# Will this change to a Trainium2 kernel pass its check?

The kernel runs 3 model parts in a row (t5enc, olmod, granited) on the 8 cores of one Trainium2 chip. It is written with Tile and Bass and kept as a source tree under src/, which a build step joins into one file. The check builds it, runs it in the instruction-level simulator with the race detector on, and compares the outputs with a reference. The source before the change passes.

## The change

~~~diff
--- a/src/common/memory.py
+++ b/src/common/memory.py
@@ -25,6 +25,10 @@
     "olmod transposes": (5, 6, 7),
     "olmod projections": (4, 3),
     "olmod": (0, 1, 2, 3, 4),
+    "olmod late transposes": (4, 5),
+    "olmod late": (0, 1, 2, 3),
+    "t5enc late": (7, 6),
+    "olmod mlp": (6, 0, 1, 2, 3),
     "granited keys": (5, 6, 7, 4),
     "granited": (0, 1, 2, 3),
 }
--- a/src/granited/config.py
+++ b/src/granited/config.py
@@ -11,7 +11,7 @@
 LANES = {0: 6}
 PIECE = 1024
 O_BEHIND = (4, 0, 0)
-HOLDS = {8: 4, 14: 5, 33: 6, 38: 7, 48: 8, 54: 9, 71: 10, 76: 11, 88: 12, 94: 13, 112: 14}
+HOLDS = {0: 4, 4: 5, 26: 6, 32: 7, 41: 8, 48: 9, 64: 10, 70: 11, 80: 12, 87: 13, 104: 14}
 SPEC = {
     "g_m": (None, EVERY),
     "w_q": (None, None, EVERY),
--- a/src/granited/plan.py
+++ b/src/granited/plan.py
@@ -5,27 +5,28 @@
 KT = 16 * KTW * 2
 def allocate(L):
     a, b, c, d, e, f, g, h = (L.arena.zone(z) for z in "abcdefgh")
-    constants(L, b)
-    b.next = L.arena.zones["b"][0] + 2 * SLOT
-    last, kt0 = slots(L, a, b, c, d, e, f)
+    constants(L, d)
+    d.next = L.arena.zones["d"][0] + 2 * SLOT
+    last = slots(L, a, b, c, d, e)
     sending(L, a)
     L.kv_ring.places.append(a.take(SLOT))
-    L.kt_ring = Ring(L.arena.tile, [kt0, g.take(KT)])
     landings(L, f, last)
     attention(L, h, f)
-    mlp(L, g, f)
+    f.next = f.hi - KT
+    L.kt_ring = Ring(L.arena.tile, [f.take(KT), g.take(KT)])
+    mlp(L, g, h)
     L.pk, L.ps = L.arena.banks("granited keys"), L.arena.banks("granited")
-def slots(L, a, b, c, d, e, f):
+def slots(L, a, b, c, d, e):
     ring = lambda *places: Ring(L.arena.tile, places)
-    L.k_ring, L.kv_ring = ring(*c.slots(SLOT, 2)), ring(c.take(SLOT))
-    q0, q1, last = c.take(2 * SLOT), a.take(2 * SLOT), a.take(SLOT)
-    late = [*e.slots(SLOT, 6), *a.slots(SLOT, 2)]
-    kt0, v0 = e.take(KT), e.take(2 * SLOT)
-    gate_up = [*b.slots(SLOT, 4), a.take(SLOT), e.take(SLOT), *d.slots(SLOT, 8), a.take(SLOT)]
-    L.gu_ring, L.d_ring = ring(*gate_up), ring(*late)
-    L.q_ring, L.v_ring = ring(q0, q1), ring(v0, d.take(2 * SLOT))
-    L.o_ring = ring(f.hi - 2 * SLOT)
-    return last, kt0
+    q0, v0, kv0, last, res = a.take(2 * SLOT), a.take(2 * SLOT), a.take(SLOT), a.take(SLOT), a.take(SLOT)
+    late = e.slots(SLOT, 6)
+    landed, q1, o = e.slots(SLOT, 2), e.take(2 * SLOT), e.take(2 * SLOT)
+    L.k_ring, L.kv_ring = ring(*d.slots(SLOT, 2)), ring(kv0)
+    first, rest = b.slots(SLOT, 2), b.slots(SLOT, 4)
+    L.gu_ring = ring(*first, *d.slots(SLOT, 4), *rest, *landed, res)
+    L.v_ring, L.q_ring, L.o_ring = ring(v0, d.take(2 * SLOT)), ring(q0, q1), ring(o)
+    L.d_ring = ring(*c.slots(SLOT, 5), *late[:3])
+    return last
 def constants(L, z):
     L.qpad, L.ptb = z("qpad", [4, 160]), z("ptb", [4, 128])
     L.vnew, L.pnew, L.knew = z("vnew", [P]), z("pnew", [P]), z("knew", [B])
--- a/src/granited/steps.py
+++ b/src/granited/steps.py
@@ -7,8 +7,8 @@
 from src.granited import attn, consts, loads, mlp, plan, qkv, residual
 from src.granited.config import B, OWN
 from src.olmod.rows import bf16_rows
-def block(L):
-    return Block(L.landings, len(L.landings))
+def block(L, others, n):
+    return Block([*L.landings, *others], len(L.landings) + n)
 def take_x(L, rows):
     L.rows = rows
     own_columns(L.kit, L.x_own[:], rows, OWN)
--- a/src/olmod/config.py
+++ b/src/olmod/config.py
@@ -22,9 +22,9 @@
 NT = 4
 NR = NG // NT
 NEG = -(2.0**100)
-WARM_A, WARM_B, WARM_Z, WARM_X = 0, 4, 9, 2
-EARLY, SHORT, LANES, PIECE = 3, 512, 5, KIB
-GATE_UP_HOLDS, DOWN_HOLDS = {14: 2}, {1: 3}
+WARM_A, WARM_B, WARM_Z, WARM_X = 0, 0, 0, 2
+EARLY, SHORT, LANES, PIECE = 4, 512, 5, KIB
+GATE_UP_HOLDS, DOWN_HOLDS = {2: 2}, {}
 SPEC = {
     "w_q": (None, EVERY),
     "w_k": (None, EVERY),
--- a/src/olmod/consts.py
+++ b/src/olmod/consts.py
@@ -2,7 +2,7 @@
 from src.common.matmul import columns_of
 from src.common.rope import rotation, signed_sines
 from src.olmod.config import B, GP, NEG, NL, NR, NT, SG
-from src.olmod.plan import new_tiles
+from src.olmod.plan import minus_half, new_tiles
 def gains(L):
     ps = L.ps.tile([B, 2, NL], F32, "ps_gain")
     L.nc.tensor.matmul(
@@ -14,7 +14,7 @@
     signed_sines(L.nc, L.row_b[:, 1, :], 64)
     ps = L.ps.tile([128, 6], F32, "ps_col")
     columns_of(L.nc, ps, [L.row_b[:, k, :] for k in range(6)], L.const.ones)
-    L.nc.vector.tensor_copy(L.cols[:], ps[:])
+    L.nc.vector.tensor_copy(L.cols[:, 0:6], ps[:])
     L.gqk = L.cols[:, 2:6]
     rotation(L.nc, L.rot, L.const.ident_f[:], L.cols[:, 0:1], L.cols[:, 1:2], 64)
 def no_tokens(L):
@@ -23,6 +23,7 @@
     L.nc.gpsimd.memset(L.v_new[:], 0.0)
 def masks(L):
     pool = L.nc.gpsimd
+    pool.memset(minus_half(L), -0.5)
     pool.memset(L.qm[:], 0.0)
     pool.memset(L.mask_a[:], NEG)
     pool.affine_select(
--- a/src/olmod/loads.py
+++ b/src/olmod/loads.py
@@ -1,9 +1,8 @@
-from src.common.base import BF16
+from src.common.base import BF16, KIB
 from src.common.layout import by_block, by_partition, by_tile
 from src.common.rope import angle_moves
 from src.common.stream import Load
 from src.olmod.config import D, DC, DOWN_HOLDS, EARLY, FL, GATE_UP_HOLDS, GU, HD, HL, LANES, NG, NJ, NL, PIECE, SHORT
-from src.olmod.plan import behind_down
 def rows(L):
     ins, b, g = L.ins, L.row_b, L.row_g
     moves = angle_moves(b, ins, 64, 2)
@@ -28,7 +27,7 @@
 def values(L, upto):
     cached(L, L.vc, "v_past", L.at_values, upto, dict(lanes=LANES, piece=PIECE))
 def output(L):
-    L.wo = L.arena.tile("wo", [128, DC, NL], BF16, L.at_w[0])
+    L.wo = L.arena.tile("wo", [128, DC, NL], BF16, L.at_out)
     L.stream.run("olmod_wo", [Load(L.wo, by_partition(L.ins["w_o"]), piece=PIECE)])
 def gate_up(L, upto):
     loads = []
@@ -41,23 +40,18 @@
     L.stream.run(f"olmod_gate_up{upto}", loads)
 def down(L):
     pairs, tail = by_block(L.ins["w_down"], 2), by_tile(L.ins["w_down"])
-    L.wd, L.wd_tiles = [[None] * 4 for _ in range(2)], [[], []]
-    at, loads = L.at_down[0], []
-    def part(name, shape, half, src, piece=PIECE):
-        nonlocal at
+    L.wd, L.wd_tiles, loads, places = [[None] * 4 for _ in range(2)], [[], []], [], iter(L.at_down)
+    def part(name, shape, half, src, at, piece=PIECE):
         L.wd_tiles[half].append(t := L.arena.tile(name, [128, *shape], BF16, at))
-        at += shape[0] * shape[1] * 2
         loads.append(Load(t, src, piece=piece, hold=DOWN_HOLDS.get(len(loads), 0)))
         return t
     for half, f0, src in ((0, 0, pairs[0]), (0, 2, pairs[1]), (1, 0, pairs[2]), (1, 2, tail[:, 6:7, :])):
-        t = part(f"d{half}{f0}", src.shape[1:], half, src)
+        t = part(f"d{half}{f0}", src.shape[1:], half, src, next(places))
         for f in range(src.shape[1]):
             cols = t[:, f, :].rearrange("p (n q k) -> p n q k", n=2, q=2)
             L.wd[half][f0 + f] = [[cols[:, n, q, :] for q in range(2)] for n in range(2)]
-    columns = tail[:, 7, :].rearrange("p (n q k) -> p n q k", n=2, q=2)
-    last = [part(f"d13{q}", [2, 512], 1, columns[:, :, q, :], None) for q in range(2)]
+    columns, at = tail[:, 7, :].rearrange("p (n q k) -> p n q k", n=2, q=2), next(places)
+    last = [part(f"d13{q}", [2, 512], 1, columns[:, :, q, :], at + 2 * KIB * q, None) for q in range(2)]
     L.wd[1][3] = [[last[q][:, n, :] for q in range(2)] for n in range(2)]
     L.stream.run("olmod_down", loads)
-    assert at == L.at_down[8]
-    behind_down(L)
 
--- a/src/olmod/plan.py
+++ b/src/olmod/plan.py
@@ -4,7 +4,7 @@
 from src.olmod.config import (
     B, D, DC, FH, FL, GP, HC, HD, HL, NG, NJ1, NL, NR, NT, PAIRS, SG,
 )
-from src.olmod.rows import ROW
+from src.olmod.rows import MINUS_HALF, ROW
 W = 8 * KIB
 GROUP = 4 * KIB
 SENDS, DIAG = 512, 2560
@@ -12,14 +12,15 @@
     L.v_dram = L.nc.dram_tensor("v_new_rows", [B, NL], BF16)
     a, b, d, e, f = (L.arena.zone(z) for z in "abdef")
     L.at_w, L.at_rows = a.slots(W, 3), a.next
+    q, k, new = ([at, at + GROUP] for at in L.at_w)
     e.next = e.hi - 6 * GROUP
-    mix, q, v = (e.slots(GROUP, 2) for _ in range(3))
+    land, out, last = (e.slots(GROUP, 2) for _ in range(3))
     b, d, f = b.slots(GROUP, 6), d.slots(GROUP, 10), f.slots(GROUP, 6)
-    L.at_keys = [*v, *q, *mix, *f]
-    L.at_values, L.at_down = [*d, b[0], b[1]], d
-    L.at_new = [L.at_w[2], L.at_w[2] + GROUP]
-    L.at_gate_up = [L.at_w[1], L.at_w[1] + GROUP, *b[2:], *q, *v, *f[:4], *L.at_new[::-1]]
-    L.at_landing, L.at_exps = mix, f[4]
+    L.at_keys = [*out, *last, *land, *f]
+    L.at_values = [b[1], *d[:4], *q, *k, b[0], *last]
+    L.at_out, L.at_new, L.at_landing, L.at_exps = out[0], new, land, f[4]
+    L.at_gate_up = [*f[:4], *d[:4], *last, *b[:2], *q, *k]
+    L.at_down, L.at_sg, L.at_z = [*d[4::2], b[2], b[3]], b[4], b[5]
     L.kc, L.vc, L.kt, L.wg, L.wu = [], [], {}, [], []
 def early(L):
     z = L.arena.zone("a")
@@ -43,13 +44,14 @@
     L.r_qk = a("r_qk", [128, 2, B], F32, L.at_new[1] + bytes_of([NG, GP, SG], BF16))
 def late(L):
     a = L.arena
+    L.tp, L.ps = a.banks("olmod late transposes"), a.banks("olmod late")
     L.a_all, L.z_all = (a.tile(n, [B, N_CORES, NL], BF16, at) for n, at in zip(("a_all", "z_all"), L.at_landing))
     L.b_all = L.d_all = a.tile("b_all", [B, N_CORES, ROW], F32, L.at_b)
     L.landings = [t[:] for t in (L.a_all, L.b_all, L.z_all)]
     softmax(L)
-    z = a.zone("g", 6400)
+    z = a.zone("a")
+    z.next = L.at_new[1]
     L.mixt, L.ss_a = z("mixt", [HL, B]), z("ss_a", [1], F32, B)
-    z.next = a.zones["g"][0] + 2 * GROUP
     L.gains = z("gains", [2, NL], parts=B)
     L.junk = [z(f"junk{n}", [128], parts=B) for n in range(2)]
     at = z.next
@@ -61,7 +63,6 @@
         for n, width, dtype in (("a_mine", NL, BF16), ("b_mine", ROW, F32), ("d_mine", ROW, F32))
     )
     L.diag = a.tile("diag", [B, B], BF16, a.zones["h"][0] + DIAG)
-    L.x1n = a.tile("x1n", [B, N_CORES, NL], F32, L.at_w[0])
     L.res = a.tile("res", [B, D], BF16, L.at_rows)
 def block(L, others, n):
     return Block([*L.landings, *others], 4 + n)
@@ -70,7 +71,7 @@
     L.qm = z("qm", [NR, NT, 32])
     L.mask_b = z("mask_b", [5, GP, SG])
     L.perm_f, L.perm = z("perm_f", [NR, NT, GP], F32), z("perm", [NR, NT, GP])
-    L.cols = z("cols", [6], F32)
+    L.cols = z("cols", [8], F32)
     L.eps, L.r_a, L.ss_m = z("eps", [1], F32), z("r_a", [1], F32, B), z("ss_m", [1], F32, B)
 def softmax(L):
     a = L.arena
@@ -82,7 +83,12 @@
     L.den, L.rden = z("den", [1], F32), z("rden", [PAIRS], F32)
     L.hid = [over(f"hid{k}", [HC], parts=B) for k in range(2)]
     L.hidt = [over(f"hidt{k}", [FH, B]) for k in range(2)]
-def behind_down(L):
-    L.sg = L.arena.tile("sg", [B, 2, FL // 2], F32, L.at_down[8])
-    L.z_mine = L.arena.tile("z_mine", [B, D], BF16, L.at_down[9])
+def minus_half(L):
+    return L.cols[:, MINUS_HALF : MINUS_HALF + 1]
+def behind_output(L):
+    L.x1n = L.arena.tile("x1n", [B, N_CORES, NL], F32, L.at_out)
+def behind_hidden(L):
+    L.ps = L.arena.banks("olmod mlp")
+    L.sg = L.arena.tile("sg", [B, 2, FL // 2], F32, L.at_sg)
+    L.z_mine = L.arena.tile("z_mine", [B, D], BF16, L.at_z)
 
--- a/src/olmod/qkv.py
+++ b/src/olmod/qkv.py
@@ -3,8 +3,9 @@
 from src.common.exchange import ONE_ROW
 from src.common.layout import blocks, every
 from src.common.matmul import accumulate, side_by_side
-from src.common.norms import by_exp, row_sums, squares
-from src.olmod.config import B, D, DC, GP, HD, HL, NG, NL, NR, NT, SG
+from src.common.norms import by_pow, row_sums, squares
+from src.olmod.config import B, D, DC, EPS, GP, HD, HL, NG, NL, NR, NT, SG
+from src.olmod.plan import minus_half
 def transpose_x(L):
     ps = L.tp.tile([128, 1024], BF16, "tp")
     bank = blocks(ps, DC, B), ps[:, : DC * B]
@@ -49,7 +50,8 @@
 def norm_qk(L):
     ps_t = L.tp.tile([128, 2, B], F32, "ps_t")
     row_sums(L.nc, ps_t[:].rearrange("p t b -> p (t b)"), L.const.ones_f[:N_CORES, :], [L.ss_all])
-    by_exp(L.nc, L.r_qk[:], ps_t[:], L.eps[:], D)
+    L.nc.vector.tensor_copy(L.r_qk[:], ps_t[:])
+    by_pow(L.nc, L.r_qk[:], L.r_qk[:], EPS, D, minus_half(L).unsqueeze(2).to_broadcast([128, 2, B]))
 def finish_qk(L):
     nc, r = L.nc, L.r_qk
     L.qt = L.arena.tile("qt", [HD, B, HL], BF16, L.at_qt)
--- a/src/olmod/residual.py
+++ b/src/olmod/residual.py
@@ -4,6 +4,7 @@
 from src.common.layout import every, every_in_blocks, span
 from src.common.matmul import side_by_side
 from src.olmod.config import B, DC, GU
+from src.olmod.plan import behind_output
 from src.olmod.rows import bf16_rows, column_halves, norm_of, rows_out
 HALF = DC // 2
 def output_projection(L):
@@ -31,7 +32,7 @@
 def first_residual(L):
     nc = L.nc
     chunks = every_in_blocks(L.a_all[:].rearrange("b r n -> b (r n)"), GU)
-    norm_of(L, L.r_a[:], L.b_all, L.ss_a[:], "b")
+    norm_of(L, L.r_a[:], L.b_all, L.ss_a[:], "b", on_pool=True)
     L.ex.received("b")(nc.vector.tensor_copy(L.a_all[:], bf16_rows(L.b_all)))
     scaled(nc, L.diag[:], L.const.ident_f[:B, :B], L.r_a[:])
     for half in range(2):
@@ -40,6 +41,7 @@
             nc.tensor.matmul(ps[:, k, :], chunk, L.diag[:], start=False, stop=True, skip_group_check=True)
         copier(nc, half)(L.x1t[:, here, :], ps[:])
 def first_residual_rows(L):
+    behind_output(L)
     x = L.xn[:].rearrange("b (r n) -> b r n", r=N_CORES)
     L.ex.received("b")(plus(L.nc, L.x1n[:], bf16_rows(L.b_all), L.r_a[:], x))
 def second_norm(L):
--- a/src/olmod/rows.py
+++ b/src/olmod/rows.py
@@ -1,8 +1,9 @@
 from src.common.base import AXXY, ALU, BF16, F32
 from src.common.evacuate import times
-from src.common.norms import by_exp, squares
-from src.olmod.config import B, D, NL
+from src.common.norms import by_exp, by_pow, squares
+from src.olmod.config import B, D, EPS, NL
 ROW = NL // 2 + 2
+MINUS_HALF = 7
 def bf16_rows(rows):
     return rows[:].bitcast(BF16)[:, :, :NL]
 def column_halves(L, name):
@@ -17,7 +18,10 @@
     for n in range(2):
         square_half(L, mine, ps, n)
         gain_half(L, mine, ps, k, 1 - n)
-def norm_of(L, out, rows, sums, key):
+def norm_of(L, out, rows, sums, key, on_pool=False):
     L.ex.received(key)(L.nc.vector.tensor_reduce(sums, rows[:, :, NL // 2 :], AXXY, ALU.add))
-    by_exp(L.nc, out, sums, L.eps[:B], D)
+    if on_pool:
+        by_pow(L.nc, out, sums, EPS, D, L.cols[:B, MINUS_HALF : MINUS_HALF + 1])
+    else:
+        by_exp(L.nc, out, sums, L.eps[:B], D)
 
--- a/src/olmod/steps.py
+++ b/src/olmod/steps.py
@@ -33,9 +33,10 @@
     warm(L, WARM_X, L.b_all[:].bitcast(BF16)[:, 0, :8], L.ex.received("b"))
     residual.first_residual(L)
 def residual_rows(L):
-    preload(L.nc, SILU)
     residual.first_residual_rows(L)
 def hidden(L):
+    plan.behind_hidden(L)
+    preload(L.nc, SILU)
     mlp.gate_up(L, 0, range(DC))
     mlp.silu_product(L, 0)
     mlp.gate_up(L, 1, range(DC // 2))
--- a/src/schedule.py
+++ b/src/schedule.py
@@ -23,25 +23,24 @@
 """
 FEED_FORWARD = """
     sent load_down olmod.allocate olmod.load_qkv olmod.load_keys:12 olmod.rows
-    L1 G:0,2 C:2,3 G:2,4 C:4,5 G:4,5 L2 L3 G:5,7 J0 D0 J1 D1 part:0 L4 L5 G:7,9 part:1 olmod.masks
-    olmod.keys:0 J2 G:9,11 Z0 olmod.keys:1 J3 G:11,13 olmod.load_values:4 olmod.keys:2 J4 G:13,15 Z1 I0 olmod.x W0
-    olmod.keys:3 J5 G:15,17 olmod.turn_x G:17,18 olmod.rotation olmod.queries G:18,19 olmod.squares olmod.gain
-    olmod.keys:4 G:19,20 olmod.new_values olmod.load_output olmod.load_gate_up:2 olmod.no_tokens olmod.place_values
-    G:20,21 olmod.rotate olmod.load_values:8 olmod.keys:5 G:21,23 olmod.keys:6 G:23,25 olmod.load_values:12
-    olmod.load_gate_up:6 olmod.keys:7 D2 part:2 olmod.keys:8 olmod.tables olmod.norm_qk olmod.keys:9 olmod.place_qk
-    olmod.keys:10,11 olmod.scores olmod.late
+    L1 G:0,2 C:2,3 G:2,4 C:4,5 G:4,5 olmod.load_values:1 J0 D0 part:0 L2 L3 G:5,7 J1 D1 L4 L5 G:7,9 part:1 olmod.masks
+    olmod.keys:0 G:9,11 Z0 olmod.keys:1 J2 G:11,13 olmod.load_values:5 olmod.keys:2,3 Z1 I0 olmod.x W0 J3 G:13,14
+    olmod.turn_x olmod.keys:4 olmod.rotation olmod.queries G:14,15 olmod.squares olmod.gain olmod.keys:5
+    olmod.load_values:10 olmod.new_values J4 olmod.keys:6 olmod.no_tokens olmod.place_values olmod.rotate
+    G:15,16 olmod.tables olmod.keys:7,8,9 olmod.norm_qk olmod.keys:10 J5 olmod.place_qk olmod.keys:11 olmod.scores
+    olmod.load_values:12 olmod.late
 """
 OLMOD = """
-    load_gate_up:15 softmax t5enc.D:3,0,3 weights t5enc.D:3,3,4 t5enc.part:3 values t5enc.Z2 load_gate_up:16 load_down
-    mix t5enc.Z3 t5enc.D4 granited.allocate granited.vectors output t5enc.part:4 t5enc.D5 granited.load_early
-    granited.constants granited.own_gains residual t5enc.part:5 residual_rows t5enc.Z4 hidden
-    granited.load_gate_up:3 down granited.load_gate_up:7 granited.rope settle sum t5enc.Z5 t5enc.rows granited.load:0
-    granited.open_x granited.keys:0,0,1,2,3 granited.idle:4 norm granited.first_x result:0 granited.project:0 result:1
-    granited.x
+    load_output load_gate_up:4 softmax weights values load_gate_up:16
+    mix t5enc.G:16,19 granited.allocate output t5enc.G:19,22
+    residual t5enc.G:22,25 load_down residual_rows hidden granited.load_early
+    down t5enc.D2 t5enc.D3 t5enc.part:2 granited.load_gate_up:3 granited.vectors granited.constants granited.own_gains
+    settle sum t5enc.part:3 granited.load_gate_up:7 granited.open_x granited.rope t5enc.Z2 t5enc.D4 t5enc.D5
+    granited.keys:0,0,1,2,3 norm granited.first_x result:0 granited.project:0 result:1 granited.x t5enc.Z3
 """
 GRANITED = """
-    attend:0 idle:16 out:0 idle:16
-    load:1 mlp:0 tables idle:10 down:0 next:1 keys:1,0,1,2,3 idle:4 project:1 attend:1 idle:16
+    t5enc.part:4 t5enc.part:5 attend:0 t5enc.Z4 idle:9 out:0 t5enc.Z5 idle:16
+    mlp:0 t5enc.rows load:1 tables idle:10 down:0 next:1 keys:1,0,1,2,3 idle:4 project:1 attend:1 idle:16
     t5enc.W1 t5enc.W2 out:1 idle:16
     load:2 mlp:1 tables idle:10 down:1 next:2 keys:2,0,1,2,3 idle:4 project:2 attend:2
     t5enc.W3 t5enc.W4 t5enc.W5 idle:9 out:2 idle:9 mlp:2 idle:9 down:2
@@ -67,9 +66,10 @@
         run("t5enc", FIRST_HIDDEN)
         t5.ring, t5.down_ring, t5.sums_ring = (arena.banks(f"t5enc {n}") for n in ("ffn", "down", "sums"))
         run("t5enc", FEED_FORWARD)
-    with ex.block(olmod.block(ol, plan.late_landings(t5), 4)):
+    t5.ring = t5.down_ring = arena.banks("t5enc late")
+    with ex.block(olmod.block(ol, plan.late_landings(t5), 2)):
         run("olmod", OLMOD)
-    with ex.block(granited.block(gr)):
+    with ex.block(granited.block(gr, [*plan.late_landings(t5), t5.pair], 3)):
         run("granited", GRANITED)
         see_all(kit.tc, kit.nc.sync, kit.stream.log, ex.log)
         run("granited", "finish")
--- a/src/t5enc/config.py
+++ b/src/t5enc/config.py
@@ -13,8 +13,7 @@
 N_SN, N_PB, N_PT = 2, 4, 8
 N_XY = 3
 N_HID = 5
-EARLY_SUMS = 3
-ALL_DVE = (3,)
+EARLY_SUMS = 2
 N_LAND = 2
 SLICES = ((0, 2), (2, 4), (4, 5))
 ORDER = [(1, j) for j in range(NF)] + [(i, j) for j in range(NF) for i in range(2, NT)]
--- a/src/t5enc/down.py
+++ b/src/t5enc/down.py
@@ -3,7 +3,7 @@
 from src.common.exchange import SLICES
 from src.common.layout import span
 from src.common.routes import on_rank0
-from src.t5enc.config import ALL_DVE, D, DC, N_HID, NF
+from src.t5enc.config import D, DC, N_HID, NF
 from src.t5enc.plan import late_slots, out_late, out_slot, out_view, part_out, part_view
 WIDE = 512
 def down(L, i, lo=0, hi=D // WIDE):
@@ -12,8 +12,7 @@
         for j in range(NF):
             hid, w = L.hid[i % N_HID][:, span(j, 1)], L.w_d[:, j, span(q, 1, WIDE)]
             L.nc.tensor.matmul(bank[:], hid, w, start=j == 0, stop=j == NF - 1)
-        copy = L.nc.vector.tensor_copy if i in ALL_DVE else copier(L.nc, q + 1)
-        copy(part_out(L, i)[:, span(q, 1, WIDE)], bank[:])
+        copier(L.nc, q + 1)(part_out(L, i)[:, span(q, 1, WIDE)], bank[:])
 def send(L, i):
     L.ex.scatter(("part", i), part_view(L, i), part_out(L, i), SLICES)
 def residual(L, i):
--- a/src/t5enc/ffn.py
+++ b/src/t5enc/ffn.py
@@ -32,7 +32,7 @@
     return activate, lambda: multiply(L, i, j, g, gu)
 def ffn_unit(L, todo):
     nc, n, c = L.nc, len(todo), L.ffn_counters
-    banks = [L.ring.bank() for _ in range(min(n, N_BANKS))]
+    banks = [L.ring.bank() for _ in range(min(n, N_BANKS, len(L.ring.places)))]
     tiles, slices = {i for i, j in todo}, {j // 2 for i, j in todo}
     done = dict(
         pe=[*(L.w_gu[n] for n in sorted(slices)), *(L.xy[i] for i in sorted(tiles))],
@@ -42,16 +42,16 @@
     )
     with c.section(**{name: {n: whole} for name, whole in done.items()}):
         for k, (i, j) in enumerate(todo):
-            if k >= N_BANKS:
-                c.wait(nc.tensor, "dve", k - N_BANKS + 1)
-            c.step(gate_and_up(L, i, j, banks[k % N_BANKS]), "pe")
+            if k >= len(banks):
+                c.wait(nc.tensor, "dve", k - len(banks) + 1)
+            c.step(gate_and_up(L, i, j, banks[k % len(banks)]), "pe")
         for k in range(n + 1):
             if k < n:
                 gu = L.gu[k % 3]
                 if k >= 3:
                     c.wait(nc.vector, "mul", k - 2)
                 c.wait(nc.vector, "pe", k + 1)
-                c.step(scale(L, gu, banks[k % N_BANKS], L.rb2[todo[k][0] % N_HID]), "dve")
+                c.step(scale(L, gu, banks[k % len(banks)], L.rb2[todo[k][0] % N_HID]), "dve")
                 c.wait(nc.scalar, "dve", k + 1)
                 c.step(gelu(L, L.gl[k % 3], gu), "act")
             if k > 0:
--- a/src/t5enc/loads.py
+++ b/src/t5enc/loads.py
@@ -33,7 +33,7 @@
     ])
 def down(L):
     w = by_tile(L.ins["w_down"])
-    L.stream.run("t5_down", [Load(L.w_d, w[:, j, :], L.w_d[:, j, :], hold=1, lanes=3, piece=1024) for j in range(NF)])
+    L.stream.run("t5_down", [Load(L.w_d, w[:, j, :], L.w_d[:, j, :], hold=1, lanes=5, piece=2048) for j in range(NF)])
 def hidden(L, n, m, name):
     lo, hi = SLICES[n]
     return Load(L.w_gu[n], by_tile(L.ins[name])[:, :, span(lo, hi - lo)], L.w_gu[n][:, m])
--- a/src/t5enc/plan.py
+++ b/src/t5enc/plan.py
@@ -76,8 +76,7 @@
 def next_landing(L, n):
     return cut(L.ssq[0], 0, [n], F32)[0:N_CORES]
 def late_landings(L):
-    at = (PART_O + EARLY_SUMS % N_LAND * 4 * KIB) // 2
-    return [L.land[:, at : at + 2 * KIB], L.pair]
+    return [L.land[:, PART_O // 2 : (PART_O + N_LAND * 4 * KIB) // 2]]
 def mix_view(L, i):
     return cut(L.mix01, 4 * KIB * i, [8, 2 * P]) if i < 2 else cut(L.land, MIX_O + 4 * KIB * (i - 2), [8, 2 * P])
 def xy_view(L, i):
~~~

## Review

The diff adds bank groups to src/common/memory.py, among them "t5enc late" (7, 6) and "olmod mlp" (6, 0, 1, 2, 3), which both contain bank 6. Which zones and banks are listed there?

~~~text
$ cat -n src/common/memory.py | sed -n '1,80p'
1	ALIGN = 256
2	ZONES = (
3	    ("shared", 2560),
4	    ("a", 35584),
5	    ("b", 24576),
6	    ("c", 20480),
7	    ("d", 40960),
8	    ("e", 49152),
9	    ("f", 24576),
10	    ("g", 11264),
11	    ("h", 3328),
12	)
13	BANK = 2048
14	BANKS = {
15	    "t5enc start": (3, 4, 5, 6, 7, 0, 1, 2),
16	    "t5enc exps": (0, 1),
17	    "t5enc products": (2,),
18	    "t5enc attention": (3,),
19	    "t5enc scores": (4, 6),
20	    "t5enc last attention": (4, 5, 6, 7, 3),
21	    "t5enc first hidden": (0, 1, 2, 3, 4, 5, 6, 7),
22	    "t5enc ffn": (0, 1, 2),
23	    "t5enc sums": (3,),
24	    "t5enc down": (5, 6, 7),
25	    "olmod transposes": (5, 6, 7),
26	    "olmod projections": (4, 3),
27	    "olmod": (0, 1, 2, 3, 4),
28	    "granited keys": (5, 6, 7, 4),
29	    "granited": (0, 1, 2, 3),
30	}
~~~

Lines 14 to 30 are a plain table of bank numbers with no ownership check in that file. Banks 6 and 7 become "t5enc late" and bank 6 also lies in "olmod mlp", a possible shared bank. The diff edits src/schedule.py: which steps of the olmod and granited blocks run there, and how are the blocks opened?

~~~text
$ cat -n src/schedule.py | sed -n '1,80p'
1	from src.common.handover import keep_rows
2	from src.common.order import see_all
3	from src.common.script import Runner
4	from src.granited import steps as granited
5	from src.granited.config import B as GRANITED_ROWS
6	from src.olmod import steps as olmod
7	from src.olmod.config import B as OLMOD_ROWS
8	from src.t5enc import plan
9	from src.t5enc import steps as t5enc
10	START = """
11	    B6 T0 U0 B1 T1 U1 B1 K0 T2 R0 K1 E0 R1 U2 E1 T3 K2 R2 E2 U3 T4 K3 R3 U4 E3 T5 K4 R4 K5 E4 U5
12	    R5 E5 Q0 V0
13	"""
14	ATTENTION = """
15	    S0 Q2 S1 Q1 P0 V5 S2 V1 P1 V4 S3 V3 P2 S4 V2 P3 S5 A0 Q3 A1 N0 P4 M0 A2 P5 S6 Q4 S7 A3 N1
16	    Q5 P6 M1 S8 A4 Y0 P7 A5 S9 N2 O0 P8 A6 X0 S10 H1 A7 M2 N3 P9 S11 O1
17	"""
18	LAST_ATTENTION = """
19	    A8 M3 A9 N4 P10 Y3 P11 X1 M4 A10 A11 F00 N5 O2 O3 M5
20	"""
21	FIRST_HIDDEN = """
22	    F01 X2 F02 F03 X3 F04 O4 O5 X4 X5
23	"""
24	FEED_FORWARD = """
25	    sent load_down olmod.allocate olmod.load_qkv olmod.load_keys:12 olmod.rows
26	    L1 G:0,2 C:2,3 G:2,4 C:4,5 G:4,5 L2 L3 G:5,7 J0 D0 J1 D1 part:0 L4 L5 G:7,9 part:1 olmod.masks
27	    olmod.keys:0 J2 G:9,11 Z0 olmod.keys:1 J3 G:11,13 olmod.load_values:4 olmod.keys:2 J4 G:13,15 Z1 I0 olmod.x W0
28	    olmod.keys:3 J5 G:15,17 olmod.turn_x G:17,18 olmod.rotation olmod.queries G:18,19 olmod.squares olmod.gain
29	    olmod.keys:4 G:19,20 olmod.new_values olmod.load_output olmod.load_gate_up:2 olmod.no_tokens olmod.place_values
30	    G:20,21 olmod.rotate olmod.load_values:8 olmod.keys:5 G:21,23 olmod.keys:6 G:23,25 olmod.load_values:12
31	    olmod.load_gate_up:6 olmod.keys:7 D2 part:2 olmod.keys:8 olmod.tables olmod.norm_qk olmod.keys:9 olmod.place_qk
32	    olmod.keys:10,11 olmod.scores olmod.late
33	"""
34	OLMOD = """
35	    load_gate_up:15 softmax t5enc.D:3,0,3 weights t5enc.D:3,3,4 t5enc.part:3 values t5enc.Z2 load_gate_up:16 load_down
36	    mix t5enc.Z3 t5enc.D4 granited.allocate granited.vectors output t5enc.part:4 t5enc.D5 granited.load_early
37	    granited.constants granited.own_gains residual t5enc.part:5 residual_rows t5enc.Z4 hidden
38	    granited.load_gate_up:3 down granited.load_gate_up:7 granited.rope settle sum t5enc.Z5 t5enc.rows granited.load:0
39	    granited.open_x granited.keys:0,0,1,2,3 granited.idle:4 norm granited.first_x result:0 granited.project:0 result:1
40	    granited.x
41	"""
42	GRANITED = """
43	    attend:0 idle:16 out:0 idle:16
44	    load:1 mlp:0 tables idle:10 down:0 next:1 keys:1,0,1,2,3 idle:4 project:1 attend:1 idle:16
45	    t5enc.W1 t5enc.W2 out:1 idle:16
46	    load:2 mlp:1 tables idle:10 down:1 next:2 keys:2,0,1,2,3 idle:4 project:2 attend:2
47	    t5enc.W3 t5enc.W4 t5enc.W5 idle:9 out:2 idle:9 mlp:2 idle:9 down:2
48	"""
49	def program(kit, t5, ol, gr):
50	    ex, arena = kit.ex, kit.arena
51	    run = Runner({
52	        "t5enc": t5enc.steps(t5),
53	        "olmod": olmod.steps(ol) | {"x": lambda: keep_rows(kit.nc, plan.out_rows(t5, OLMOD_ROWS), ol.xn[:])},
54	        "granited": granited.steps(gr) | {"x": lambda: granited.take_x(gr, ol.res[0:GRANITED_ROWS, :])},
55	    })
56	    t5enc.open_layer(t5)
57	    ol.ss_all, gr.before = plan.next_landing(t5, 2 * OLMOD_ROWS), ol
58	    olmod.open_layer(ol)
59	    run("t5enc", START)
60	    t5enc.late_constants(t5)
61	    with ex.block(plan.block(t5)):
62	        plan.attention_banks(t5)
63	        run("t5enc", ATTENTION)
64	        t5.ring = arena.banks("t5enc last attention")
65	        run("t5enc", LAST_ATTENTION)
66	        t5.ring = arena.banks("t5enc first hidden")
67	        run("t5enc", FIRST_HIDDEN)
68	        t5.ring, t5.down_ring, t5.sums_ring = (arena.banks(f"t5enc {n}") for n in ("ffn", "down", "sums"))
69	        run("t5enc", FEED_FORWARD)
70	    with ex.block(olmod.block(ol, plan.late_landings(t5), 4)):
71	        run("olmod", OLMOD)
72	    with ex.block(granited.block(gr)):
73	        run("granited", GRANITED)
74	        see_all(kit.tc, kit.nc.sync, kit.stream.log, ex.log)
75	        run("granited", "finish")
~~~

The schedule lines show the old order of the blocks; with the diff, t5enc.G:16 to 25 moves into the olmod block on banks 7 and 6 and the diff cuts the list of banks in src/t5enc/ffn.py by len(L.ring.places). How does ffn_unit reuse a bank, which waits guard it, and does its section contain all counted steps?

~~~text
$ cat -n src/t5enc/ffn.py | sed -n '1,75p'
1	from src.common.base import ACTF, P
2	from src.common.evacuate import times
3	from src.common.matmul import accumulate
4	from src.t5enc.config import KT_D, N_HID, NF
5	from src.t5enc.plan import weights_of, xy_view
6	N_BANKS = 3
7	def gate_and_up(L, i, j, bank):
8	    xy = xy_view(L, i)
9	    for half in range(2):
10	        pairs = [(weights_of(L, half, k, j), xy[:, k // 2, k % 2 * P : (k % 2 + 1) * P]) for k in range(KT_D)]
11	        last = accumulate(L.nc, bank[:, half * P : (half + 1) * P], pairs)
12	    return last
13	def scale(L, gu, bank, rb2):
14	    return times(
15	        L.nc,
16	        gu[:].rearrange("p (h t) -> p h t", h=2),
17	        bank[:, 0 : 2 * P].rearrange("p (h t) -> p h t", h=2),
18	        rb2[:].unsqueeze(1).broadcast_to([P, 2, P]),
19	    )
20	def gelu(L, g, gu):
21	    return L.nc.scalar.activation(out=g[:], in_=gu[:, 0:P], func=ACTF.Gelu_apprx_tanh)
22	def multiply(L, i, j, g, gu):
23	    return times(L.nc, L.hid[i % N_HID][:, j * P : (j + 1) * P], g[:], gu[:, P : 2 * P])
24	def ffn_up(L, i, j):
25	    bank = L.ring.bank()
26	    gate_and_up(L, i, j, bank)
27	    n = NF * i + j
28	    gu, g = L.gu[n % 3], L.gl[n % 3]
29	    def activate():
30	        scale(L, gu, bank, L.rb2[i % N_HID])
31	        gelu(L, g, gu)
32	    return activate, lambda: multiply(L, i, j, g, gu)
33	def ffn_unit(L, todo):
34	    nc, n, c = L.nc, len(todo), L.ffn_counters
35	    banks = [L.ring.bank() for _ in range(min(n, N_BANKS))]
36	    tiles, slices = {i for i, j in todo}, {j // 2 for i, j in todo}
37	    done = dict(
38	        pe=[*(L.w_gu[n] for n in sorted(slices)), *(L.xy[i] for i in sorted(tiles))],
39	        dve=[*banks, *(L.rb2[i % N_HID] for i in sorted(tiles))],
40	        act=[],
41	        mul=[*L.gu[:n], *L.gl[:n], *(L.hid[i % N_HID] for i in sorted(tiles))],
42	    )
43	    with c.section(**{name: {n: whole} for name, whole in done.items()}):
44	        for k, (i, j) in enumerate(todo):
45	            if k >= N_BANKS:
46	                c.wait(nc.tensor, "dve", k - N_BANKS + 1)
47	            c.step(gate_and_up(L, i, j, banks[k % N_BANKS]), "pe")
48	        for k in range(n + 1):
49	            if k < n:
50	                gu = L.gu[k % 3]
51	                if k >= 3:
52	                    c.wait(nc.vector, "mul", k - 2)
53	                c.wait(nc.vector, "pe", k + 1)
54	                c.step(scale(L, gu, banks[k % N_BANKS], L.rb2[todo[k][0] % N_HID]), "dve")
55	                c.wait(nc.scalar, "dve", k + 1)
56	                c.step(gelu(L, L.gl[k % 3], gu), "act")
57	            if k > 0:
58	                c.wait(nc.vector, "act", k)
59	                m = k - 1
60	                c.step(multiply(L, *todo[m], L.gl[m % 3], L.gu[m % 3]), "mul")
~~~

The schedule lines send t5enc part 2 in FEED_FORWARD and parts 3 to 5 in the olmod block; the diff sends parts 2 and 3 in the olmod block and parts 4 and 5 in the granited block, lowers EARLY_SUMS to 2 and rewrites late_landings in src/t5enc/plan.py. Which t5enc landing, hidden and out slots exist, and at which offsets?

~~~text
$ cat -n src/t5enc/plan.py | sed -n '1,80p'
1	from src.common.arena import cut
2	from src.common.base import BF16, F32, KIB, N_CORES, P
3	from src.common.exchange import Block
4	from src.t5enc.config import (
5	    DC, DH, EARLY_SUMS, HEADS, KT_D, N_HID, N_LAND, N_PB, N_PT, N_SN, N_XY, NF, NT, SLICES, SSQ_GROUPS, STRIP, T, D,
6	)
7	MIX_O = 0
8	PART_O = 0
9	SEND_O = 8 * KIB
10	XYRAW_O = 16 * KIB
11	SUM_O = 19 * KIB
12	ROWS_O = 20 * KIB
13	SST_O = ROWS_O + (NT - 1) * DC * 2
14	LAND = 24 * KIB
15	SN_O = 0
16	PB_O = SN_O + N_SN * T * 4
17	PT_O = PB_O + N_PB * T * 2
18	JUNK_O = PT_O
19	SCRATCH = PT_O + N_PT * T * 2
20	def allocate(L):
21	    a = L.arena
22	    L.pair = L.nc.dram_tensor("t5_pair", [P, (NT - 1) * D], BF16)[:, :]
23	    e, f = a.zone("e"), a.zone("f")
24	    L.land, L.scratch = e("land", [LAND // 2]), f("scratch", [SCRATCH // 2])
25	    L.at_k = e.next
26	    w_k, w_q, w_v = (e(name, [KT_D, DC]) for name in ("w_k", "w_q", "w_v"))
27	    L.w_qkv = [w_q, w_k, w_v]
28	    L.xt, L.xyraw = cut(L.land, 0, [KT_D, T]), cut(L.land, XYRAW_O, [2, T])
29	    L.junk = cut(L.scratch, JUNK_O, [D])
30	    x, xy = a.zone("b"), a.zone("b")
31	    L.x = [x(f"x{i}", [D]) for i in range(NT)]
32	    L.xy = [xy(f"xy{i}", [16 * P]) for i in range(NT)]
33	    weights, down = a.zone("d"), a.zone("c")
34	    L.w_gu = [weights(f"w_gu{lo}", [2, KT_D, (hi - lo) * P]) for lo, hi in SLICES]
35	    L.w_d = down("w_d", [NF, D])
36	    attention(L, a.zone("a"))
37	    strips, ffn = a.zone("g"), a.zone("g")
38	    L.bias = [strips(f"bias{h}", [STRIP]) for h in range(HEADS)]
39	    feed_forward(L, ffn, a.zone("h"))
40	def attention(L, z):
41	    L.w_o = z("w_o", [KT_D, DC])
42	    L.qt, L.kt = z("qt", [2, T]), z("kt", [2, T])
43	    L.rb = z("rb", [T], F32)
44	    L.xs, L.xres = z("xs", [NT, DC]), z("xres", [2, T])
45	    L.mixq = [z(f"mixq{n}", [DC]) for n in range(2)]
46	    L.mixt = [z(f"mixt{n}", [2 * P]) for n in range(2)]
47	    L.xyp = [z(f"xyp{n}", [2 * P]) for n in range(N_XY)]
48	    L.sq = [z(f"sq{n}", [2 * P]) for n in range(N_XY)]
49	    L.ssqcol = [z(f"ssqcol{n}", [32]) for n in range(2)]
50	    L.ssqrow = [z(f"ssqrow{n}", [32 * len(group)]) for n, group in enumerate(SSQ_GROUPS)]
51	    L.v = z("v", [NT, HEADS, DH + 1])
52	    L.flip = z("flip", [P])
53	    L.g_a, L.g_af, L.g_m = z("g_a", [KT_D]), z("g_af", [KT_D], F32), z("g_m", [2])
54	    L.ssx, L.rstd, L.split = z("ssx", [NT], F32), z("rstd", [NT], F32), z("split", [NT, 2])
55	    L.nmax = z("nmax", [2 * 2 * NT], F32)
56	    L.rinv = z("rinv", [NT, HEADS], F32)
57	    z.next = z.hi - 32
58	    L.mhalf = z("mhalf", [1], F32)
59	def feed_forward(L, z, sums):
60	    L.hid = [z(f"hid{n}", [NF * P]) for n in range(N_HID)]
61	    L.gu = [z(f"gu{n}", [2 * P]) for n in range(3)]
62	    L.gl = [z(f"gl{n}", [P]) for n in range(3)]
63	    L.rb2 = [z(f"rb2_{n}", [P], F32) for n in range(N_HID)]
64	    L.sst = cut(L.land, SST_O, [2, 8, 32])
65	    L.sum = cut(L.land, SUM_O, [DC], F32)
66	    L.ssq = [sums(f"ssq_in{n}", [8 * 32 * len(group)]) for n, group in enumerate(SSQ_GROUPS)]
67	    L.ssq2, L.rstd2, L.split2 = sums("ssq2", [NT, 8], F32), sums("rstd2", [NT], F32), sums("split2", [NT, 2])
68	def attention_banks(L):
69	    a = L.arena
70	    L.pt_bank, (L.o_bank,), L.s = a.fixed("t5enc exps"), a.fixed("t5enc products"), a.fixed("t5enc scores", 1024)
71	    L.ring = a.banks("t5enc attention")
72	def block(L):
73	    L.mix01 = L.arena.tile("mix01", [P, 2 * 8 * 2 * P], BF16, L.at_k)
74	    free = [L.land[:, LAND // 2 - 16 :], L.mix01[:]]
75	    return Block([*free, *(t[:] for t in (*L.xy, *L.ssq))], 2 * NT + len(SSQ_GROUPS) + EARLY_SUMS + 2)
76	def next_landing(L, n):
77	    return cut(L.ssq[0], 0, [n], F32)[0:N_CORES]
78	def late_landings(L):
79	    at = (PART_O + EARLY_SUMS % N_LAND * 4 * KIB) // 2
80	    return [L.land[:, at : at + 2 * KIB], L.pair]
~~~

The ffn lines show PE waiting for the dve count k - N_BANKS + 1 before reusing a bank, which with two banks becomes k - 1; late_landings covered one 4 KiB slot and L.pair. Open hazards: landing slots of parts 2 to 5, bank 6 shared, overlays of zones, section counts across blocks. Where do part, out and late slots lie?

~~~text
$ cat -n src/t5enc/plan.py | sed -n '76,140p'
76	def next_landing(L, n):
77	    return cut(L.ssq[0], 0, [n], F32)[0:N_CORES]
78	def late_landings(L):
79	    at = (PART_O + EARLY_SUMS % N_LAND * 4 * KIB) // 2
80	    return [L.land[:, at : at + 2 * KIB], L.pair]
81	def mix_view(L, i):
82	    return cut(L.mix01, 4 * KIB * i, [8, 2 * P]) if i < 2 else cut(L.land, MIX_O + 4 * KIB * (i - 2), [8, 2 * P])
83	def xy_view(L, i):
84	    return L.xy[i][:].rearrange("p (r c) -> p r c", r=8)
85	def part_view(L, i):
86	    return cut(L.land, PART_O + 4 * KIB * (i % N_LAND), [8, DC])
87	def part_out(L, i):
88	    return cut(L.land, SEND_O + 4 * KIB * (i % N_LAND), [D])
89	def weights_of(L, half, k, j):
90	    n = j // 2
91	    return L.w_gu[n][:, half, k, (j - SLICES[n][0]) * P : (j + 1 - SLICES[n][0]) * P]
92	def out_view(L):
93	    return L.xy[0][:].rearrange("p (r c) -> p r c", r=8)
94	def out_late(L):
95	    return L.pair.rearrange("p (r c) -> p r c", r=8)
96	def out_slot(L, i):
97	    return cut(L.land, ROWS_O + (i - 1) % (NT - 1) * DC * 2, [DC])
98	def late_slots(L):
99	    return cut(L.land, ROWS_O, [(NT - 1) * DC])
100	def out_rows(L, n):
101	    return out_view(L)[0:n].rearrange("b r c -> b (r c)")
102	def ssq_group(i):
103	    return next(n for n, group in enumerate(SSQ_GROUPS) if i in group)
104	def ssq_view(L, i):
105	    n = ssq_group(i)
106	    view = L.ssq[n][:].rearrange("p (r k c) -> p r k c", r=8, c=32)
107	    return view[:, :, SSQ_GROUPS[n].index(i), :]
~~~

The plan lines up to 80 give PART_O = 0 and SEND_O = 8 KiB inside L.land of zone e, so two 4 KiB landing slots precede the send area; olmod slots in zones b and d overlay the t5enc tiles xy and w_gu, which late G steps still use. Which olmod offsets lie where before the change?

~~~text
$ cat -n src/olmod/plan.py | sed -n '1,80p'
1	from src.common.base import BF16, F32, KIB, N_CORES, bytes_of
2	from src.common.exchange import Block
3	from src.common.memory import ALIGN
4	from src.olmod.config import (
5	    B, D, DC, FH, FL, GP, HC, HD, HL, NG, NJ1, NL, NR, NT, PAIRS, SG,
6	)
7	from src.olmod.rows import ROW
8	W = 8 * KIB
9	GROUP = 4 * KIB
10	SENDS, DIAG = 512, 2560
11	def places(L):
12	    L.v_dram = L.nc.dram_tensor("v_new_rows", [B, NL], BF16)
13	    a, b, d, e, f = (L.arena.zone(z) for z in "abdef")
14	    L.at_w, L.at_rows = a.slots(W, 3), a.next
15	    e.next = e.hi - 6 * GROUP
16	    mix, q, v = (e.slots(GROUP, 2) for _ in range(3))
17	    b, d, f = b.slots(GROUP, 6), d.slots(GROUP, 10), f.slots(GROUP, 6)
18	    L.at_keys = [*v, *q, *mix, *f]
19	    L.at_values, L.at_down = [*d, b[0], b[1]], d
20	    L.at_new = [L.at_w[2], L.at_w[2] + GROUP]
21	    L.at_gate_up = [L.at_w[1], L.at_w[1] + GROUP, *b[2:], *q, *v, *f[:4], *L.at_new[::-1]]
22	    L.at_landing, L.at_exps = mix, f[4]
23	    L.kc, L.vc, L.kt, L.wg, L.wu = [], [], {}, [], []
24	def early(L):
25	    z = L.arena.zone("a")
26	    z.next = L.at_rows
27	    L.xn = z("xn", [D], parts=B)
28	    L.at_vn = z.next
29	    L.row_b, L.row_g = z("row_b", [6, 128], parts=1), z("row_g", [2, NL], parts=1)
30	    L.at_b = z.next
31	    L.rot = z("rot", [128], F32)
32	    L.xt = z("xt", [DC, B])
33	    L.sq = z("sq", [2 * HL, B])
34	    L.ss_mine = z("ss_mine", [2 * B], F32, parts=1)
35	    L.at_qt = z.next
36	    L.qkg, L.qk_rot = z("qkg", [2 * HL, B], F32), z("qk_rot", [2 * HL, B], F32)
37	    masks(L, L.arena.zone("h", SENDS))
38	    L.tp, L.ps = L.arena.banks("olmod transposes"), L.arena.banks("olmod projections")
39	def new_tiles(L):
40	    a = L.arena.tile
41	    L.v_new = a("v_new", [128, NG, HD], BF16, L.at_new[0])
42	    L.kt_new = a("kt_new", [128, NG, GP, SG], BF16, L.at_new[1])
43	    L.r_qk = a("r_qk", [128, 2, B], F32, L.at_new[1] + bytes_of([NG, GP, SG], BF16))
44	def late(L):
45	    a = L.arena
46	    L.a_all, L.z_all = (a.tile(n, [B, N_CORES, NL], BF16, at) for n, at in zip(("a_all", "z_all"), L.at_landing))
47	    L.b_all = L.d_all = a.tile("b_all", [B, N_CORES, ROW], F32, L.at_b)
48	    L.landings = [t[:] for t in (L.a_all, L.b_all, L.z_all)]
49	    softmax(L)
50	    z = a.zone("g", 6400)
51	    L.mixt, L.ss_a = z("mixt", [HL, B]), z("ss_a", [1], F32, B)
52	    z.next = a.zones["g"][0] + 2 * GROUP
53	    L.gains = z("gains", [2, NL], parts=B)
54	    L.junk = [z(f"junk{n}", [128], parts=B) for n in range(2)]
55	    at = z.next
56	    L.mt_all = z("mt_all", [DC, B])
57	    L.x1t = a.tile("x1t", [128, DC, B], BF16, at)
58	    sends = a.zone("h", SENDS)
59	    L.a_mine, L.b_mine, L.d_mine = (
60	        a.tile(n, [B, width], dtype, sends.take(-(-bytes_of([width], dtype) // ALIGN) * ALIGN))
61	        for n, width, dtype in (("a_mine", NL, BF16), ("b_mine", ROW, F32), ("d_mine", ROW, F32))
62	    )
63	    L.diag = a.tile("diag", [B, B], BF16, a.zones["h"][0] + DIAG)
64	    L.x1n = a.tile("x1n", [B, N_CORES, NL], F32, L.at_w[0])
65	    L.res = a.tile("res", [B, D], BF16, L.at_rows)
66	def block(L, others, n):
67	    return Block([*L.landings, *others], 4 + n)
68	def masks(L, z):
69	    L.mask_a = z("mask_a", [NT, GP])
70	    L.qm = z("qm", [NR, NT, 32])
71	    L.mask_b = z("mask_b", [5, GP, SG])
72	    L.perm_f, L.perm = z("perm_f", [NR, NT, GP], F32), z("perm", [NR, NT, GP])
73	    L.cols = z("cols", [6], F32)
74	    L.eps, L.r_a, L.ss_m = z("eps", [1], F32), z("r_a", [1], F32, B), z("ss_m", [1], F32, B)
75	def softmax(L):
76	    a = L.arena
77	    columns, z, over = a.zone("a"), a.zone("f"), a.zone("f")
78	    columns.next, z.next, over.next = L.at_vn + NL * 2, L.at_exps, L.at_exps
79	    L.mx, L.shift = columns("mx", [5], F32), columns("shift", [1], F32)
80	    L.sums = z("sums", [5], F32)
~~~

The olmod plan lines put eps, r_a and cols in zone h after the masks and late sends at h+512; slots in b equal xy0 to xy5 by size, likely freed after G. The diff changes the second zone given to granited mlp from f to h and takes the first kt_ring place from f, the second still from g. Which granited tiles lie in a, e, f, g, h and from which offsets?

~~~text
$ cat -n src/granited/plan.py | sed -n '1,80p'
1	from src.common.arena import Ring
2	from src.common.base import BF16, F32, KIB, P
3	from src.granited.config import B, D, E, KTW, LAYERS, OWN
4	SLOT = 4 * KIB
5	KT = 16 * KTW * 2
6	def allocate(L):
7	    a, b, c, d, e, f, g, h = (L.arena.zone(z) for z in "abcdefgh")
8	    constants(L, b)
9	    b.next = L.arena.zones["b"][0] + 2 * SLOT
10	    last, kt0 = slots(L, a, b, c, d, e, f)
11	    sending(L, a)
12	    L.kv_ring.places.append(a.take(SLOT))
13	    L.kt_ring = Ring(L.arena.tile, [kt0, g.take(KT)])
14	    landings(L, f, last)
15	    attention(L, h, f)
16	    mlp(L, g, f)
17	    L.pk, L.ps = L.arena.banks("granited keys"), L.arena.banks("granited")
18	def slots(L, a, b, c, d, e, f):
19	    ring = lambda *places: Ring(L.arena.tile, places)
20	    L.k_ring, L.kv_ring = ring(*c.slots(SLOT, 2)), ring(c.take(SLOT))
21	    q0, q1, last = c.take(2 * SLOT), a.take(2 * SLOT), a.take(SLOT)
22	    late = [*e.slots(SLOT, 6), *a.slots(SLOT, 2)]
23	    kt0, v0 = e.take(KT), e.take(2 * SLOT)
24	    gate_up = [*b.slots(SLOT, 4), a.take(SLOT), e.take(SLOT), *d.slots(SLOT, 8), a.take(SLOT)]
25	    L.gu_ring, L.d_ring = ring(*gate_up), ring(*late)
26	    L.q_ring, L.v_ring = ring(q0, q1), ring(v0, d.take(2 * SLOT))
27	    L.o_ring = ring(f.hi - 2 * SLOT)
28	    return last, kt0
29	def constants(L, z):
30	    L.qpad, L.ptb = z("qpad", [4, 160]), z("ptb", [4, 128])
31	    L.vnew, L.pnew, L.knew = z("vnew", [P]), z("pnew", [P]), z("knew", [B])
32	    L.rot, L.turn = z("rot", [2, P]), z("turn", [E], F32)
33	    L.angles, L.cs = z("angles", [2, P], parts=1), z("cs", [2], F32)
34	    L.gain0 = z("gain0", [16])
35	    L.gains, L.half_gains = z("gains", [2, LAYERS, 2]), z("half_gains", [2, LAYERS, 2], F32)
36	    L.hot, L.stack = z("hot", [B]), z("stack", [B])
37	    L.stack32, L.eye = z("stack32", [B], F32), z("eye", [E], F32)
38	    L.x_own = z("x_own", [OWN], parts=B)
39	    at = z.next
40	    L.xa0, L.sq0 = z("xa_0", [8, 64]), z("sq_0", [512])
41	    L.osb = L.arena.tile("osb", [B, P, 2], BF16, at)
42	    L.eps = z("eps", [1], F32)
43	def landings(L, z, last):
44	    L.got = {}
45	    for l in range(LAYERS):
46	        for kind, shape in (("xa", [8, 64]), ("mix", [8, 64]), ("xm", [8, 64]), ("hid", [8, 128])):
47	            if kind == "xa" and l == 0:
48	                continue
49	            L.got[kind, l] = z(f"{kind}{l}", shape)
50	    for kind, l in [key for key in L.got if key[0][0] == "x"]:
51	        L.got[kind + "_ss", l] = L.arena.tile(f"{kind}{l}_ss", [8, 2 * B], BF16, z.take(256))
52	    L.got["last", 0] = L.arena.tile("in_last", [B, 8, OWN], BF16, last)
53	    L.landings = [t[:] for t in L.got.values()]
54	def sending(L, z):
55	    spaced = lambda: Ring(L.arena.tile, z.slots(256, 2))
56	    L.pay_ring, L.mt_ring, L.ht_ring, L.row_ring = (spaced() for _ in range(4))
57	    L.x_ring = z.ring([64], F32)
58	def attention(L, z, small):
59	    L.p, L.part = z("p", [KTW]), z("part", [P], F32, E)
60	    L.lr, L.r = z("lr", [B], F32), z("r", [B], F32)
61	    L.kvs, L.qt = z("kvs", [P]), z("qt", [64])
62	    L.diag, L.hotp = z("diag", [P]), z("hotp", [B])
63	    L.junk_ring = z.ring([B], F32)
64	    L.st, L.st2 = small("st", [8], F32), small("st2", [8], F32)
65	def mlp(L, z, small):
66	    L.th, L.ga, L.hid = z("th", [P], F32), z("ga", [P], F32), z("hid", [P])
67	    L.gx, L.sq = z("gx", [64], F32), z("sq", [64])
68	    L.lastx = small("lastx", [64])
69	    L.stm = small("stm", [8], F32)
~~~

The granited lines show allocate placing tiles, rings and banks; with the diff d_ring takes, beside five slots of c, e+0, e+4 and e+8 KiB, the two part landings and send slot 0 of t5enc, and of mlp's tiles lastx and stm move from f to h. New hazards: D5 now writes a send slot before Z3, and load:0 has gone. What do scatter, Block, received and the sending of a part order in src/common/exchange.py?

~~~text
$ grep -rnE '^ *(class|def|return|with|for|if|else|self\.|assert|wait|sem|[a-z_.]+\(|[a-z_, ]+ = )' src/common/exchange.py
10:class Block(NamedTuple):
13:class Exchange:
14:    def __init__(self, tc):
15:        self.tc, self.nc, self.cc = tc, tc.nc, None
16:        self.log = []
18:    def block(self, b):
19:        with self.tc.collective(replica_groups=GROUPS, shared_outs=b.landings, sems=b.exchanges) as self.cc:
20:            self.sem, self.owed, self.sent = {}, {}, {}
22:            assert len(self.sem) == b.exchanges
23:        self.cc = None
24:    def _sem(self, key):
25:        if key not in self.sem:
26:            self.sem[key] = self.cc.sems[len(self.sem)]
27:        return self.sem[key]
28:    def send(self, key, dst, src, pattern=SLOTS, how="repeat"):
29:        inc = self.cc.remote_dma_broadcast_einops(dst, src, remote_sem=self._sem(key), **{how: pattern})
30:        self.owed[key] = self.owed.get(key, 0) + inc
31:        self.sent.setdefault(key, []).append(self.cc.last_trigger)
32:        self.log.append(self.cc.last_trigger.ins.name)
33:    def arrive(self, key, aps, hold=False):
34:        mark = self.cc.wait_inc(self.sem[key], self.owed[key], acquire=aps, block_collective=hold)
35:        self.log.append(mark.ins.name)
36:        return mark
37:    def gather(self, key, dst, src, pattern=SLOTS):
38:        self.send(key, dst, src, pattern)
39:        self._arrive_alone(key, dst)
40:        return dst
41:    def gather_later(self, key, dst, src, pattern=SLOTS):
42:        self.send(key, dst, src, pattern)
43:        return lambda: self.forget_own_send(key, self.arrive(key, [dst], hold=True))
44:    def scatter(self, key, dst, src, pattern):
45:        self.send(key, dst, src, pattern, how="rearrange")
46:        self._arrive_alone(key, dst)
47:    def _arrive_alone(self, key, dst):
48:        self.nc.gpsimd.nop()
49:        self.forget_own_send(key, self.arrive(key, [dst]))
50:    def received(self, key):
51:        return lambda inst: self.forget_own_send(key, inst)
52:    def to_rank0(self, key, place, src, acquire=()):
53:        sem = self._sem(key)
(52 lines in all)
~~~

Those lines showed that a block asserts as many keys as exchanges and that scatter issues a gpsimd nop and then a wait_inc that acquires its destination; forget_own_send and most of to_rank0 are not shown. It matters for D5 overwriting send slot 1 after part 3 but before Z3. What does forget_own_send do, and does to_rank0 count one key?

~~~text
$ cat -n src/common/exchange.py | sed -n '44,100p'
44	    def scatter(self, key, dst, src, pattern):
45	        self.send(key, dst, src, pattern, how="rearrange")
46	        self._arrive_alone(key, dst)
47	    def _arrive_alone(self, key, dst):
48	        self.nc.gpsimd.nop()
49	        self.forget_own_send(key, self.arrive(key, [dst]))
50	    def received(self, key):
51	        return lambda inst: self.forget_own_send(key, inst)
52	    def to_rank0(self, key, place, src, acquire=()):
53	        sem = self._sem(key)
54	        for rank, target, masks in per_core(self.tc, ENG.Pool):
55	            self.cc.remote_dma(
56	                place(rank), src, remote_sem=sem, pid=target.pnc, routing_id=target.rid, dma_engine_mask=masks[rank]
57	            )
58	            if rank == 0:
59	                self.cc.wait_inc(sem, sum(m.bit_count() for m in masks), acquire=list(acquire))
60	    def forget_own_send(self, key, inst):
61	        for trigger in self.sent[key]:
62	            forget(
63	                self.tc, inst, trigger, "the arrivals cover this core's own block",
64	                query=mybir.DependencyQuery.ANY_SYNC,
65	            )
66	    def settle(self, *sources):
67	        for t in sources:
68	            self.nc.gpsimd.memset(t[0:1, 0:1], 0.0)
~~~

Those lines show one semaphore per to_rank0 key, and forget_own_send calling forget for the instruction it is given and each trigger of its key; what a later writer of src waits for is in the library, so the D5 overwrite stays unclosed. With load:0 gone in the diff, which granited load functions still queue layer 0 gate, up and down weights, and in which ring order with HOLDS?

~~~text
$ grep -rnE 'HOLDS|gu_ring|d_ring|def (load|gate|down|early|weights|layer|run|rest|idle|vectors|out|keys)|k_ring|kt_ring|q_ring|v_ring|o_ring|"(load|load_early|load_gate_up|mlp|down|vectors|x|open_x|next)"|stream|loads\.|upto|early' src/granited
src/granited/config.py:14:HOLDS = {8: 4, 14: 5, 33: 6, 38: 7, 48: 8, 54: 9, 71: 10, 76: 11, 88: 12, 94: 13, 112: 14}
src/granited/mlp.py:6:def out_proj(L, l):
src/granited/mlp.py:12:def gate_up(L, l):
src/granited/mlp.py:29:    L.stream.payload_sent()
src/granited/mlp.py:30:def down(L, l):
src/granited/attn.py:65:    L.stream.payload_sent()
src/granited/plan.py:12:    L.kv_ring.places.append(a.take(SLOT))
src/granited/plan.py:13:    L.kt_ring = Ring(L.arena.tile, [kt0, g.take(KT)])
src/granited/plan.py:20:    L.k_ring, L.kv_ring = ring(*c.slots(SLOT, 2)), ring(c.take(SLOT))
src/granited/plan.py:25:    L.gu_ring, L.d_ring = ring(*gate_up), ring(*late)
src/granited/plan.py:26:    L.q_ring, L.v_ring = ring(q0, q1), ring(v0, d.take(2 * SLOT))
src/granited/plan.py:27:    L.o_ring = ring(f.hi - 2 * SLOT)
src/granited/plan.py:50:    for kind, l in [key for key in L.got if key[0][0] == "x"]:
src/granited/plan.py:63:    L.junk_ring = z.ring([B], F32)
src/granited/steps.py:37:    loads.begin(L)
src/granited/steps.py:38:    def down(l):
src/granited/steps.py:40:    def keys(l, *groups):
src/granited/steps.py:47:        "vectors": lambda: loads.vectors(L),
src/granited/steps.py:48:        "own_gains": lambda: loads.own_gains(L),
src/granited/steps.py:50:        "open_x": lambda: residual.open_x(L, L.before.x1t),
src/granited/steps.py:52:        "load_early": lambda: loads.until(L, 0, "q"),
src/granited/steps.py:53:        "load_gate_up": lambda n: loads.until(L, 0, f"gu{n}"),
src/granited/steps.py:54:        "load": lambda l: loads.until(L, l, "d3"),
src/granited/steps.py:61:        "mlp": lambda l: mlp.gate_up(L, l),
src/granited/steps.py:62:        "down": down,
src/granited/steps.py:63:        "next": lambda l: residual.send(L, "xa", l, L.y),
src/granited/loads.py:5:from src.common.stream import Load
src/granited/loads.py:6:from src.granited.config import HOLDS, LANES, LAYERS, O_BEHIND, OWN, PIECE
src/granited/loads.py:21:        yield f"k{n}", L.k_ring, (1, 2048), [(slice(0, 1), k[:, n : n + 1])]
src/granited/loads.py:22:    yield "kv", L.kv_ring, (2, 8, 128), [(0, rows["w_k"]), (1, rows["w_v"])]
src/granited/loads.py:23:    yield "q", L.q_ring, (8, 512), quarters(8, rows["w_q"])
src/granited/loads.py:24:    yield "v", L.v_ring, (16, 256), quarters(16, v)
src/granited/loads.py:27:            yield "o", L.o_ring, (16, 256), quarters(16, by_tile(ins["w_o"][l]))
src/granited/loads.py:29:        yield f"gu{n}", L.gu_ring, (2, 1, 1024), [(m, rows[w][:, n : n + 1]) for m, w in sides]
src/granited/loads.py:32:        yield f"d{n}", L.d_ring, (2, 1024), parts
src/granited/loads.py:36:def until(L, l, upto):
src/granited/loads.py:38:    while (l, upto) not in L.w:
src/granited/loads.py:43:            when = dict(hold=HOLDS.get(n, 0), lanes=LANES.get(n, 0))
src/granited/loads.py:45:            loads.append(Load(t, src, t[:, where], piece=piece, **when))
src/granited/loads.py:46:    L.stream.run(f"granited_{l}_{upto}", loads)
(47 lines in all)
~~~

The result shows until walking one sequence, so load:1 likely still brings the layer 0 d tiles before down:0; the diff's HOLDS now tie loads 0 and 4 to payloads 4 and 5. A hold on a payload that needs the held load would deadlock. Who calls payload_sent, how does a hold wait, and what does by_pow do?

~~~text
$ grep -rnE 'payload|def by_pow|by_pow\(|def warm|warm\(|WARM_[ABZ]|\.hold|self\.behind|ALU\.pow|for _ in range\((n|count|times)\)|def bank|L\.cols\b.*=|mhalf' src
src/olmod/down.py:37:    L.stream.payload_sent()
src/olmod/down.py:55:    L.stream.payload_sent()
src/olmod/config.py:25:WARM_A, WARM_B, WARM_Z, WARM_X = 0, 4, 9, 2
src/olmod/attn.py:57:    L.stream.payload_sent()
src/olmod/plan.py:73:    L.cols = z("cols", [6], F32)
src/olmod/steps.py:5:from src.olmod.config import DC, EPS, FH, NG, WARM_A, WARM_B, WARM_X, WARM_Z
src/olmod/steps.py:10:def warm(L, n, *behind):
src/olmod/steps.py:26:    warm(L, WARM_A)
src/olmod/steps.py:31:    warm(L, WARM_B)
src/olmod/steps.py:33:    warm(L, WARM_X, L.b_all[:].bitcast(BF16)[:, 0, :8], L.ex.received("b"))
src/olmod/steps.py:51:    warm(L, WARM_Z)
src/olmod/residual.py:23:    L.stream.payload_sent()
src/common/arena.py:18:    def bank(self, name, shape, dtype, n):
src/common/arena.py:20:    def banks(self, stage):
src/common/arena.py:35:        return [self.take(size) for _ in range(n)]
src/common/arena.py:45:    def bank(self, name="bank"):
src/common/stream.py:16:        self.payloads = tc.alloc_semaphore("payloads")
src/common/stream.py:32:        if load.hold:
src/common/stream.py:33:            sp.wait_ge(self.payloads, load.hold)
src/common/stream.py:43:    def payload_sent(self):
src/common/stream.py:44:        self.nc.gpsimd.nop().then_inc(self.payloads, 1)
src/common/matmul.py:35:    for _ in range(n):
src/common/norms.py:7:def by_pow(nc, out, sums, eps, width, minus_half):
src/common/norms.py:9:    nc.gpsimd.tensor_tensor(out, out, minus_half, ALU.pow)
src/granited/mlp.py:29:    L.stream.payload_sent()
src/granited/attn.py:65:    L.stream.payload_sent()
src/granited/residual.py:36:    L.stream.payload_sent()
src/t5enc/stats.py:7:    by_pow(L.nc, rstd, ssq, RMS_EPS, D, L.mhalf[:, 0:1].broadcast_to([P, rstd.shape[1]]))
src/t5enc/plan.py:58:    L.mhalf = z("mhalf", [1], F32)
src/t5enc/steps.py:17:    nc.gpsimd.memset(L.mhalf[:], -0.5)
src/t5enc/steps.py:102:        "sent": lambda: L.stream.payload_sent(),
~~~

Those lines place payload_sent at attn 57, residual 23, down 37 and 55 in olmod, and norms:9 puts the pow on gpsimd; warm with count 0 is not shown. SP waits in line for payloads, so load_gate_up:7 may now block rope. Which olmod steps draw PSUM tiles from L.ps and L.tp, which accumulations stay open, and what else runs on sync?

~~~text
$ grep -rnE 'L\.tp\.|L\.ps\.(tile|bank)|L\.ps\b.*for |start=False|"rope"|def rope|nc\.sync\.|self\.nc\.sync\b' src
src/olmod/down.py:18:        L.ps_z = [[L.ps.tile([128, 512], F32, "ps_z") for q in range(2)] for n in range(2)]
src/olmod/mlp.py:7:        L.ps_gu = [L.ps.tile([128, HC], F32, "ps_gu") for _ in range(2)]
src/olmod/mlp.py:18:    tp = L.tp.tile([128, FH, B], BF16, "tp")
src/olmod/attn.py:11:        ps = L.tp.tile([128, n, 128], BF16, "tp")
src/olmod/attn.py:16:    L.ps_s = [L.ps.tile([128, 512 if k < 4 else 128], F32, "ps_s") for k in range(5)]
src/olmod/attn.py:26:                ps[32 * t : 32 * t + 32, :], L.qm[:, rnd, t, :], cols, start=False, stop=rnd == NR - 1
src/olmod/attn.py:36:        ps = L.tp.tile([128, j1 - j0, PAIRS], BF16, "tp")
src/olmod/attn.py:41:    ps = L.ps.tile([128, PAIRS], F32, "ps_den")
src/olmod/attn.py:46:        L.ps_mix = L.ps.tile([128, PAIRS], F32, "ps_mix")
src/olmod/attn.py:53:    ps = L.tp.tile([B, HL, HD], BF16, "tp")
src/olmod/rows.py:9:    tiles = [L.ps.tile([128, 128], F32, name) for _ in range(2)]
src/olmod/consts.py:7:    ps = L.ps.tile([B, 2, NL], F32, "ps_gain")
src/olmod/consts.py:15:    ps = L.ps.tile([128, 6], F32, "ps_col")
src/olmod/steps.py:11:    idle(L.nc, L.tp.bank("ps_warm"), L.const.zeros, n, *behind)
src/olmod/qkv.py:9:    ps = L.tp.tile([128, 1024], BF16, "tp")
src/olmod/qkv.py:16:    L.ps_qk = L.ps.tile([128, 2 * HL, B], F32, "ps_qk")
src/olmod/qkv.py:24:    ps_ss = L.ps.tile([1, 2, B], F32, "ps_ss")
src/olmod/qkv.py:31:    ps = L.ps.tile([128, 2 * HL, B], F32, "ps_rot")
src/olmod/qkv.py:37:    ps_v = L.ps.tile([128, NL], F32, "ps_v")
src/olmod/qkv.py:50:    ps_t = L.tp.tile([128, 2, B], F32, "ps_t")
src/olmod/residual.py:13:        ps = L.tp.tile([128, HALF, B], BF16, "tp")
src/olmod/residual.py:25:    L.ps_x1 = [L.ps.tile([128, HALF, B], F32, "ps_x1") for _ in range(2)]
src/olmod/residual.py:40:            nc.tensor.matmul(ps[:, k, :], chunk, L.diag[:], start=False, stop=True, skip_group_check=True)
src/common/stream.py:31:        sp = self.nc.sync
src/common/stream.py:42:            self.log.append(self.nc.sync.dma_start(out=load.part, in_=load.src, **kw).ins.name)
src/granited/mlp.py:7:    y, wo, mix = L.ps.bank("yo"), L.w[l, "o"], L.got["mix", l]
src/granited/mlp.py:13:    nc, xa, gu = L.nc, L.got["xm", l], L.ps.bank("gu")
src/granited/mlp.py:22:    side_by_side(nc, outs, columns, range(5, 16), start=False, each=each)
src/granited/mlp.py:31:    y, hid = L.ps.bank("yd"), L.got["hid", l]
src/granited/attn.py:7:    sc = L.ps.bank("sc")
src/granited/attn.py:25:    nc, pt = L.nc, L.ps.bank("pt")
src/granited/attn.py:32:    pn = L.ps.bank("pn")
src/granited/attn.py:43:    nc, vsb, mx = L.nc, L.w[l, "v"], L.ps.bank("mx")
src/granited/attn.py:51:                nc.tensor.matmul(mx[0:64, 0:128], L.vnew[:, 0:64], L.pnew[:], start=False, stop=False)
src/granited/consts.py:20:def rope(L):
src/granited/steps.py:30:        ps = L.ps.tile([B, 128], BF16, "fin")
src/granited/steps.py:49:        "rope": lambda: consts.rope(L),
src/granited/qkv.py:22:    kvp, wkv = L.ps.bank("kvp"), L.w[l, "kv"]
src/granited/qkv.py:30:    qp, wq = L.ps.bank("qp"), L.w[l, "q"]
src/granited/qkv.py:43:    kr, L.vn = L.ps.bank("kr"), L.ps.bank("vn")
(48 lines in all)
~~~

Scores takes five ps_s tiles, residual two ps_x1, mlp pairs, down four ps_z; ps_x1 is one accumulation left open. The output stopped at 40 of 48 lines, so the sync users in t5enc were not shown. Rope's body was not read. Does the changed kernel pass despite these open points?

## Verdict

1. The change runs G:16,25 in the olmod block on banks 7 and 6, moves parts 2, 4 and 5 one block later (part 3 stays in the olmod block), and re-places tiles and holds.
2. PSUM: "olmod late" uses 0 to 3 and "t5enc late" 7 and 6, so the open ps_x1 pair (residual.py:25,40) is not under G. "olmod mlp" takes bank 6 after the last G in program order. ffn.py:45-47 with two banks waits for dve k-1, the step that read that bank.
3. Landings: parts 2 and 3 follow Z0 and Z1; parts 4 and 5 open a block after Z2 and Z3. The keys match exchange.py:22: two fewer in olmod, three (parts 4, 5, likely rows) more in granited.
4. SBUF: b[2] to b[5], d[4] to d[9] are loaded or written after G:22,25; d[0] to d[3] after G:11,13. The late olmod tiles leave g, where hid lives, for at_new[1], after scores. granited loads follow hidden.
5. Holds: olmod sends likely are payloads 2 to 5 (attn:57, residual:23, down:37,55), so q's likely hold 5 precedes the layer 0 mix.
6. Open: what orders D5's write after part 3's send; the size of KT, rope's body and t5enc's sync users were not read. Open but weighed as likely harmless: passes.

Forecast: passes.

## The check

~~~text
tile_stack_t5enc_olmod_granited.py: 50 modules, 2285 lines
Relative error of output 0 in the simulator: 4.475e-03
Relative error of output 1 in the simulator: 6.724e-03
Relative error of output 2 in the simulator: 7.566e-03
1 passed
~~~

## What the pass rests on

The check answers that the changed kernel passes, with errors below 8e-3 on the three outputs. In the diff, three-unit G steps of the olmod block get two banks, so the PE wait in src/t5enc/ffn.py now guards a bank reuse. Where are the section around it, c.wait and c.step defined?

~~~text
$ grep -rnE 'def section|def step|def wait|class Counters|tile_critical|critical|then_inc|wait_ge|forget\(' src/common
src/common/evacuate.py:9:    forget(tc, b, a, "different PSUM quadrants, disjoint writes")
src/common/section.py:1:class Counters:
src/common/section.py:5:    def section(self, **done):
src/common/section.py:7:        return self.tc.tile_critical(name=self.name, done=done)
src/common/section.py:8:    def step(self, inst, name):
src/common/section.py:9:        inst.then_inc(self.sems[name], 1)
src/common/section.py:10:    def wait(self, engine, name, value):
src/common/section.py:11:        engine.wait_ge(self.sems[name], value)
src/common/stream.py:26:        with self.tc.tile_critical(name=name, done=done) as section:
src/common/stream.py:33:            sp.wait_ge(self.payloads, load.hold)
src/common/stream.py:35:            sp.wait_ge(sem, before)
src/common/stream.py:38:        sp.dma_start(out=out, in_=load.src, **kw).then_inc(sem, 16)
src/common/stream.py:44:        self.nc.gpsimd.nop().then_inc(self.payloads, 1)
src/common/stream.py:49:        with short, self.tc.tile_critical(name=name, done={(sem, 16 * len(moves)): tiles}) as section:
src/common/stream.py:51:                nc.scalar.dma_start(out=part, in_=src).then_inc(sem, 16)
src/common/order.py:3:def forget(tc, inst, target, reason, **kw):
src/common/exchange.py:62:            forget(
~~~

The output puts section, step and wait in src/common/section.py over tile_critical, with raw then_inc and wait_ge; what the library tracks inside was not shown. The patch is to remove the PE wait of ffn_unit. How does the counter keep its semaphores between sections?

~~~text
$ cat -n src/common/section.py | sed -n '1,12p'
1	class Counters:
2	    def __init__(self, tc, name, *names):
3	        self.tc, self.name = tc, name
4	        self.sems = {n: tc.alloc_semaphore(f"{name}_{n}") for n in names}
5	    def section(self, **done):
6	        done = {(self.sems[n], value): tiles for n, at in done.items() for value, tiles in at.items()}
7	        return self.tc.tile_critical(name=self.name, done=done)
8	    def step(self, inst, name):
9	        inst.then_inc(self.sems[name], 1)
10	    def wait(self, engine, name, value):
11	        engine.wait_ge(self.sems[name], value)
~~~

The section is tile_critical, called with done. Whether instructions inside such a section get waits from the library decides if a dropped PE wait would leave a race. Which lines of the library define tile_critical?

~~~text
$ grep -rnE 'def tile_critical|critical section|in_critical|manual sync|no automatic|inside a critical' lib/concourse/tile.py
(library or docs, not printed)
~~~

Section.py shows counters on semaphores, a section as tile_critical, and waits that are plain wait_ge lines. What the section tracks was not shown, so that stays open. Does the run report a race when the PE wait before bank reuse is gone?

In the olmod block, G:16,19, G:19,22 and G:22,25 each put three gate-and-up products into one section, while "t5enc late" has two banks. The third product rewrites the first bank, and the PE wait for the dve count 1 is what holds it until scale has read the first product. Sections of at most three products on the three "t5enc ffn" banks never reach that wait. Without it, PE likely writes bank 7 while DVE still reads it, with nothing to order them, so the race detector should stop the run.

~~~diff
--- a/src/t5enc/ffn.py
+++ b/src/t5enc/ffn.py
@@ -42,8 +42,6 @@
     )
     with c.section(**{name: {n: whole} for name, whole in done.items()}):
         for k, (i, j) in enumerate(todo):
-            if k >= len(banks):
-                c.wait(nc.tensor, "dve", k - len(banks) + 1)
             c.step(gate_and_up(L, i, j, banks[k % len(banks)]), "pe")
         for k in range(n + 1):
             if k < n:
~~~

The kernel should build; in the run the race detector should raise RaceCondition between a PE matmul of the third product and the DVE read of the first product, both in a "t5enc late" PSUM bank.

~~~text
tile_stack_t5enc_olmod_granited.py: 50 modules, 2283 lines
E   concourse.bass_interp.WorkerRaceCondition: Worker process crashed during simulation: 1 (exit code 1), 2 (exit code 1), 3 (exit code 1), 4 (exit code 1), 5 (exit code 1), 6 (exit code 1), 7 (exit code 1), 8 (exit code 1)
E   Worker 1 raised bass_rust.PsumBankConflict: PSUM bank conflict (core 0): PE WRITE(bank_3845) and the earlier DVE READ(bank_3845) both use PSUM bank 7, partitions 0-31, and nothing orders them: the earlier instruction is DVE instruction #272 and engine PE is only synchronized with DVE instructions through #269. Two engines may not access one 2048-byte PSUM bank within the same 32-partition quadrant at the same time, reads included and whether or not their bytes overlap (here partitions 0-127 on DVE and 0-127 on PE): the bank is one single-ported RAM per partition and the hardware does not arbitrate. On trn2 the NEFF runs to completion and NRT reports TRAINIUM_NC_ERROR_TYPE_PSUM_COLLISION (NRT_EXEC_COMPLETED_WITH_ERR, code 1004), a colliding read can return corrupted data and a colliding Activation or DVE write is mostly dropped; measured for every pairing of a PE write, an Activation read or write and a DVE read or write in one block, clean across quadrants and across banks. Order the two with a semaphore wait, or put them on different banks. (neuron-cc's scheduler fences such pai
E   Prior Instruction I-3946 : DVE TensorTensor wait:S[ffn_dve]>=16 out=[dt.bfloat16@gu0_170_set:[[256, 128], [1, 256]]] in=[dt.float32@bank_3845_set:[[512, 128], [1, 256]], dt.float32@rb2_0_176_set:[[128, 128], [0, 2], [1, 128]]] op=AluOpType.mult  update:S[ffn_dve]++1 layer=timed_kernel
E   Current Instruction I-3913 :  PE Matmult out=[dt.float32@bank_3845_set:[[512, 128], [1, 128]]] in=[dt.bfloat16@xy3_121_set:[[2048, 128], [1, 128]], dt.bfloat16@w_gu2_125_set+128:[[8192, 128], [1, 128]]] start_tensor_calc=True stop_tensor_calc=False tile_size=(128, 128) tile_position=(0, 0)  layer=timed_kernel
E   Prior READ AP: PhysicalAccessPattern(ap=[[512, 128], [1, 256]], offset=0, dtype=dt.float32, dynamic_ap_info=None, memref='bank_3845', memsetref='bank_3845_set', shape_register=None, bass_ap=None)
E   Current WRITE AP: PhysicalAccessPattern(ap=[[512, 128], [1, 128]], offset=0, dtype=dt.float32, dynamic_ap_info=None, memref='bank_3845', memsetref='bank_3845_set', shape_register=None, bass_ap=None)
E   Prior Instruction Traceback:
E     File "test_sim_stack_t5enc_olmod_granited.py", line 1161, in test_tile_stack_t5enc_olmod_granited
E       _rtest()
E     File "test_sim_stack_t5enc_olmod_granited.py", line 867, in test_tile_stack_t5enc_olmod_granited
E       _ret = tile_stack_t5enc_olmod_granited_kernel(tc, ins, outs)
E     File "src/main.py:17, in tile_stack_t5enc_olmod_granited_kernel
E       schedule__program(kit, *(common_kit__Layer(kit, name, ins, out) for name, out in zip(SPECS, outs)))
E     File "src/schedule.py:71, in schedule__program
E       run("olmod", schedule__OLMOD)
E     File "src/common/script.py:9, in __call__
E       self.tables[other or layer][name](*(int(n) for n in numbers.split(",") if n))
E     File "src/t5enc/steps.py:104, in <lambda>
E       "G": lambda n, m: t5enc_ffn__ffn_unit(L, t5enc_config__ORDER[n:m]),
E     File "src/t5enc/ffn.py:52, in t5enc_ffn__ffn_unit
E       c.step(t5enc_ffn__scale(L, gu, banks[k % len(banks)], L.rb2[todo[k][0] % t5enc_config__N_HID]), "dve")
E     File "src/t5enc/ffn.py:14, in t5enc_ffn__scale
E       return common_evacuate__times(
E     File "src/common/evacuate.py:13, in common_evacuate__times
E       return nc.vector.tensor_tensor(out, a, b, common_base__ALU.mult)
E   Current Instruction Traceback:
E     File "test_sim_stack_t5enc_olmod_granited.py", line 1161, in test_tile_stack_t5enc_olmod_granited
E       _rtest()
E     File "test_sim_stack_t5enc_olmod_granited.py", line 867, in test_tile_stack_t5enc_olmod_granited
E       _ret = tile_stack_t5enc_olmod_granited_kernel(tc, ins, outs)
E     File "src/main.py:17, in tile_stack_t5enc_olmod_granited_kernel
E       schedule__program(kit, *(common_kit__Layer(kit, name, ins, out) for name, out in zip(SPECS, outs)))
E     File "src/schedule.py:71, in schedule__program
E       run("olmod", schedule__OLMOD)
E     File "src/common/script.py:9, in __call__
E       self.tables[other or layer][name](*(int(n) for n in numbers.split(",") if n))
E     File "src/t5enc/steps.py:104, in <lambda>
E       "G": lambda n, m: t5enc_ffn__ffn_unit(L, t5enc_config__ORDER[n:m]),
E     File "src/t5enc/ffn.py:45, in t5enc_ffn__ffn_unit
E       c.step(t5enc_ffn__gate_and_up(L, i, j, banks[k % len(banks)]), "pe")
...
E       last = common_matmul__accumulate(L.nc, bank[:, half * common_base__P : (half + 1) * common_base__P], pairs)
E     File "src/common/matmul.py:6, in common_matmul__accumulate
E       last = nc.tensor.matmul(
E   (The other workers' errors are in this exception's `raised`, and on stderr.)
1 failed
~~~

## Why

In the changed kernel, each of G:16,19, G:19,22 and G:22,25 runs three products in one ffn_unit section on two banks, 7 and 6 ("t5enc late"). In src/t5enc/ffn.py, PE waits on the ffn "dve" semaphore before the third product rewrites the first bank. Removing only that wait made all eight workers crash; worker 1 reported a PE matmul write from gate_and_up and the earlier DVE read by scale, both on bank 7, with nothing ordering them. This isolates that wait; the landings, zone overlays and holds were not isolated.

In these runs, the products of one ffn_unit section held where each had a bank of its own or where PE waited for the DVE read of a bank before rewriting it; rewriting a bank without that wait failed.

Read before the verdict: src/common/memory.py:1-80, src/schedule.py:1-80, src/t5enc/ffn.py:1-75, src/t5enc/plan.py:1-80, src/t5enc/plan.py:76-140, src/olmod/plan.py:1-80, src/granited/plan.py:1-80, src/common/exchange.py:44-100.
